# Will this change to a Trainium2 kernel pass its check?

The kernel runs 3 model parts in a row (gptneo, difft, gpt2xl) on the 8 cores of one Trainium2 chip. It is written with Tile and Bass and kept as a source tree under src/, which a build step joins into one file. The check builds it, runs it in the instruction-level simulator with the race detector on, and compares the outputs with a reference. The source before the change passes.

## The change

~~~diff
--- a/src/difft/config.py
+++ b/src/difft/config.py
@@ -9,13 +9,13 @@
     return OWN * len(CHUNKS[c])
 def first_slot(c):
     return OWN if c == "a" else 0
-_AT = {"a": dict(rd0="d.fa", h01="g.db", o1="d.fa", dn1="d.qb", mid1="d.fa", h0="g.ub", qkv="g.ub", att="g.db", o="g.db", mid="g.db", up="d.fa", dn="d.fa", fin="d.qb", out="d.ub", out1="end"),
+_AT = {"a": dict(rd0="d.fa", h01="g.db", o1="d.fa", dn1="d.qb", mid1="d.fa", h0="g.ub", qkv="g.ub", att="g.db", o="g.db", mid="g.db", up="d.fa", dn="d.fa", fin="d.qb", out="x.a", out1="end"),
        "b": dict(rd0="d.ub", h01="d.qb", o1="x.a", dn1="x.f", mid1="d.ub", h0="d.fa", qkv="d.qb", att="d.qb", o="d.ab", mid="x.a", up="d.ub", dn="d.db", fin="x.f", out="end", out1="end")}
 def _per_chunk(name, size, first, last):
     return {f"d.{name}.{c}": (size(c), _AT[c].get(first, first), _AT[c].get(last, last)) for c in CHUNKS}
 BUFFERS = {
-    "d.wqkv": (KD * 576 * 2, "g.ub", "d.qb"),
-    "d.wo": (2 * D * 2, "g.ub", "d.ab"),
+    "d.wqkv": (KD * 576 * 2, "g.fa", "d.qb"),
+    "d.wo": (2 * D * 2, "g.fa", "d.ab"),
     "d.wgu": (KD * 2 * HID * 2, "g.ub", "d.ub"),
     "d.wdn": (KF * D * 2, "g.ub", "d.db"),
     "d.cols": (24 * 4, "g.qa", "x.a"),
--- a/src/gpt2xl/config.py
+++ b/src/gpt2xl/config.py
@@ -14,9 +14,9 @@
     "x.cols": (91 * 4, "g.qa", "end"),
     "x.cols.rows": (256, "load", "g.qa"),
     "x.mask": (4, "load", "x.a"),
-    "x.raw": (B * 512, "g.db", "d.fa"),
-    "x.kT": (2 * B * PITCH * 2, "d.fa", "x.a"),
-    "x.v": (B * 256 * 2, "d.qb", "x.a"),
+    "x.raw": (B * 512, "g.db", "d.qb"),
+    "x.kT": (2 * B * PITCH * 2, "d.qb", "x.a"),
+    "x.v": (B * 256 * 2, "d.ab", "x.a"),
     "x.qz": (6 * ZPITCH * 2, "d.qb", "x.a"),
     "x.x3": (SLOTS * 2, "d.qb", "x.a"),
     "x.hs": (SLOTS * 2, "d.qb", "x.a"),
@@ -37,6 +37,7 @@
     "x.rd": (8 * SLOTS * 2, "d.db", "end"),
     "x.y": (SLOTS * 2, "end", "end"),
     "x.rows": (D * 2, "end", "end"),
+    "x.all": (8 * D * 2, "end", "end"),
 }
 EXCHANGES = {
     "x.h0": ("tokens", "x.hs", "x.h", KD, OWN, 1),
--- a/src/gpt2xl/ffn.py
+++ b/src/gpt2xl/ffn.py
@@ -1,7 +1,9 @@
+from src.common.evac import evac
 from src.common.matmul import weights_still
 from src.common.norm import blocks
+from src.common.transpose import turn
 from src.common.types import ACTF, BF16
-from src.gpt2xl.config import B, D, HID, KD, KF, OWN
+from src.gpt2xl.config import B, D, HID, KD, KF, OWN, OWNERS
 from src.gpt2xl.oproj import partial
 from src.gpt2xl.qkv import sequences
 def up(ctx):
@@ -17,7 +19,15 @@
     w, hid, rows = ctx.xw["dn"], ctx.arena["x.hid"], dict(blocks(HID))
     yield from partial(ctx, "x.d", range(KF), lambda k, d, n: w(k)[:, d * 128 : d * 128 + n], lambda k: hid[0 : rows[k], k, :])
 def finish(ctx):
-    y = ctx.arena.new("x.y", [128, KD, OWN], BF16)
+    a, nc, n = ctx.arena, ctx.nc, OWN
+    y, rows, every = a.new("x.y", [128, KD, n], BF16), a.new("x.rows", [n, D], BF16), a.new("x.all", [n, 8, D], BF16)
+    exchange = ctx.mesh.open("x.all", [every])
     yield from ctx.ex["x.d"].sums(y)
-    ctx.nc.vector.tensor_add(out=y[:], in0=y[:], in1=ctx.arena["x.x1"][:])
+    nc.vector.tensor_add(out=y[:], in0=y[:], in1=a["x.x1"][:])
+    for d0, d1 in ((0, 8), (8, 12)):
+        evac(ctx, rows[:, d0 * 128 : d1 * 128].rearrange("p (b r) -> p b r", r=128), turn(ctx, [y[:, d, :] for d in range(d0, d1)], 128, n))
+    evac(ctx, rows[:, 1536:D], turn(ctx, [y[0:64, 12, :]], 64, n)[:, 0, :])
+    exchange.gather(0, rows[:])
+    exchange.wait(nc.sync, 0)
+    nc.sync.dma_start(out=ctx.outs[2].rearrange("(r j) d -> j r d", j=n), in_=every[:, 0:OWNERS, :])
 
--- a/src/gpt2xl/load.py
+++ b/src/gpt2xl/load.py
@@ -43,9 +43,8 @@
         for pair in range(2):
             bank = turn(ctx, [raw[:, j, 2 * pair : 2 * pair + 2, :].rearrange("p h e -> p (h e)") for j in range(STAGE)], 128, 128)
             evac(ctx, kT[:, pair, n * STAGE : (n + 1) * STAGE, 0:PAST], bank, on="act")
-            yield True
+        yield True
 def values(ctx):
-    ctx.nc.vector.memset(ctx.arena.new("x.qz", [128, 2, 3, ZPITCH], BF16)[:], 0.0)
     ctx.xv = []
     for b in range(0, B, STAGE):
         ctx.xv.append(ctx.arena.piece("x.v", b * 512, [128, STAGE, 4, 64], BF16))
--- a/src/gpt2xl/qkv.py
+++ b/src/gpt2xl/qkv.py
@@ -1,7 +1,7 @@
 from src.common.matmul import weights_still
 from src.common.norm import blocks, mean_f32, mean_of, norm, spread
 from src.common.types import ALU, BF16, F32
-from src.gpt2xl.config import B, D, EPS, GROUP, KD, OWN, OWNERS, PAST, QKV, SCALE
+from src.gpt2xl.config import B, D, EPS, GROUP, KD, OWN, OWNERS, PAST, QKV, SCALE, ZPITCH
 def first_norm(ctx):
     a, nc, n = ctx.arena, ctx.nc, OWN
     x3, h = a.new("x.x3", [128, KD, n], BF16), ctx.ex["x.h0"]
@@ -21,7 +21,8 @@
 def qkv(ctx):
     a, nc = ctx.arena, ctx.nc
     qT, vT = a.new("x.qT", [128, 2, B], F32), a.new("x.vT", [128, 2, B], F32)
-    kT, qz = a["x.kT"], a["x.qz"]
+    kT, qz = a["x.kT"], a.new("x.qz", [128, 2, 3, ZPITCH], BF16)
+    nc.vector.memset(qz[:], 0.0)
     def done(m, bank):
         what, pair = m
         bias = ctx.x(f"b_{what}", pair)
--- a/src/gptneo/config.py
+++ b/src/gptneo/config.py
@@ -7,8 +7,8 @@
     return 128 * len(CHUNKS[c])
 def slots(c):
     return OWN * len(CHUNKS[c])
-_AT = {"a": dict(sum="g.fa", o1="g.ob", dn1="g.ub", qkv="g.qa", att="g.qb", o="g.qb", mid="g.qb", up="g.fa", dn="g.fa", fin="g.ub", out="d.ub", out1="end"),
-       "b": dict(sum="g.db", o1="g.fa", dn1="d.fa", qkv="g.qb", att="g.ob", o="g.ob", mid="g.fa", up="g.ub", dn="g.db", fin="d.fa", out="d.ub", out1="end")}
+_AT = {"a": dict(mid1="g.ob", sum="g.fa", o1="g.ob", dn1="g.ub", qkv="g.qa", att="g.qb", o="g.qb", mid="g.qb", up="g.fa", dn="g.fa", fin="g.ub", out="x.a", out1="end"),
+       "b": dict(mid1="g.fa", sum="g.db", o1="g.fa", dn1="d.fa", qkv="g.qb", att="g.ob", o="g.ob", mid="g.fa", up="g.ub", dn="g.db", fin="d.fa", out="x.a", out1="end")}
 def _per_chunk(name, size, first, last):
     return {f"g.{name}.{c}": (size(c), _AT[c].get(first, first), _AT[c].get(last, last)) for c in CHUNKS}
 BUFFERS = {
@@ -33,8 +33,8 @@
     **_per_chunk("qT", lambda c: HEADS * tokens(c) * 2, "qkv", "att"),
     **_per_chunk("mixT", lambda c: HEADS * tokens(c) * 2, "att", "o"),
     **_per_chunk("so", lambda c: KD * tokens(c) * 2, "o", "o1"),
-    **_per_chunk("ro", lambda c: KD * tokens(c) * 2, "o", "mid"),
-    **_per_chunk("yo", lambda c: KD * slots(c) * 2, "mid", "mid"),
+    **_per_chunk("ro", lambda c: KD * tokens(c) * 2, "o", "mid1"),
+    **_per_chunk("yo", lambda c: KD * slots(c) * 2, "mid", "mid1"),
     **_per_chunk("x1", lambda c: KD * slots(c) * 4, "mid", "fin"),
     **_per_chunk("hs", lambda c: KD * slots(c) * 2, "mid", "up"),
     **_per_chunk("hag", lambda c: KD * tokens(c) * 2, "mid", "up"),
--- a/src/schedule.py
+++ b/src/schedule.py
@@ -27,56 +27,53 @@
 def g_qa(c):
     weave(g_qkv.qkv(c, "a"), (prepare(c), 4, 1))
 def g_qb(c):
-    weave(g_qkv.qkv(c, "b"), (chain(g_attn.attention(c, "a"), g_oproj.project(c, "a")), 1, 0.8), (g_oproj.middle(c, "a"), 12, 1))
+    weave(g_qkv.qkv(c, "b"), (chain(g_attn.attention(c, "a"), g_oproj.project(c, "a")), 1, 0.8))
 def g_ob(c):
     run(g_load.weights_down(c))
-    run(g_attn.attention(c, "b"), g_oproj.project(c, "b"))
+    weave(g_attn.attention(c, "b"), (g_oproj.middle(c, "a"), 1, 1.3))
+    run(g_oproj.project(c, "b"))
 def g_fa(c):
-    weave(chain(g_ffn.up(c, "a"), g_ffn.down(c, "a")), (g_oproj.middle(c, "b"), 8, 2.5), (g_finish.sums(c, "a"), 27, 4))
+    d_load.weights1(c)
+    weave(chain(g_ffn.up(c, "a"), g_ffn.down(c, "a")), (g_oproj.middle(c, "b"), 9, 2.5), (g_finish.sums(c, "a"), 27, 4))
 def g_ub(c):
-    c.stream.gate(c.ex["g.d.a"].exchange.got[3])
-    d_load.weights1(c)
+    weave(g_ffn.up(c, "b"), (g_finish.finish(c, "a"), 4, 1), (d_qkv.qkv(c, "a"), 11, 1.2))
+    c.stream.gate(c.ex["d.h0.a"].exchange.got[1])
     d_load.weights2(c)
-    weave(g_ffn.up(c, "b"), (g_finish.finish(c, "a"), 5, 1), (d_qkv.qkv(c, "a"), 13, 1.2))
 def g_db(c):
     x_load.raw_keys(c)
     weave(g_ffn.down(c, "b"), (chain(d_attn.attention(c, "a"), d_oproj.project(c, "a")), 1, 0.9), (d_oproj.middle(c, "a"), 13, 1), (g_finish.sums(c, "b"), 12, 3))
 def d_fa(c):
-    weave(chain(d_ffn.up(c, "a"), d_ffn.down(c, "a"), x_load.keys(c)), (g_finish.finish(c, "b"), 1, 3))
+    weave(chain(d_ffn.up(c, "a"), d_ffn.down(c, "a")), (g_finish.finish(c, "b"), 1, 2))
 def d_qb(c):
     c.stream.gate(c.ex["d.h0.b"].exchange.got[1])
     x_load.weights1(c)
+    main = chain(d_qkv.qkv(c, "b"), x_load.keys(c), x_qkv.qkv(c))
+    weave(main, (chain(d_finish.finish(c, "a"), x_qkv.first_norm(c)), 6, 1), (d_attn.attention(c, "b"), 5, 2))
+def d_ab(c):
     x_load.values(c)
-    c.x_att = x_attn.attention(c)
-    main = chain(d_qkv.qkv(c, "b"), x_qkv.qkv(c), part(c.x_att, 6))
-    weave(main, (chain(d_finish.finish(c, "a"), x_qkv.first_norm(c)), 6, 1), (d_attn.attention(c, "b"), 5, 2.2))
-def d_ab(c):
     run(d_oproj.project(c, "b"))
 def x_a(c):
-    weave(chain(c.x_att, x_oproj.project(c)), (d_oproj.middle(c, "b"), 2, 2))
+    c.out = [Output(c, 0, f"g.nat.{k}", g_config.slots(k), g_config.D) for k in "ab"] + [Output(c, 1, "d.nat.a", d_config.slots("a"), d_config.D)]
+    turns = [o.turn(c.arena[y], o.width) for o, y in zip(c.out, ("g.y.a", "g.y.b", "d.y.a"))]
+    weave(chain(x_attn.attention(c), x_oproj.project(c)), (d_oproj.middle(c, "b"), 4, 2), (chain(*turns), 1, 1))
 def d_ub(c):
+    c.out_sent = output.send(c, "first", c.out)
     c.stream.gate(c.ex["d.h1.b"].exchange.got[1])
     x_load.weights2(c)
     x_load.weights3(c)
-    c.out = [Output(c, 0, f"g.nat.{k}", g_config.slots(k), g_config.D) for k in "ab"] + [Output(c, 1, "d.nat.a", d_config.slots("a"), d_config.D)]
-    turns = [o.turn(c.arena[y], o.width) for o, y in zip(c.out, ("g.y.a", "g.y.b", "d.y.a"))]
-    weave(d_ffn.up(c, "b"), (x_oproj.middle(c), 3, 2), (chain(*turns), 2, 0.7))
-    c.out_sent = output.send(c, "first", c.out)
+    weave(d_ffn.up(c, "b"), (x_oproj.middle(c), 3, 2))
 def d_db(c):
-    run(d_ffn.down(c, "b"))
     tiles = [token_tiles(c, 0, g_config.CHUNKS[k], g_config.OWN) for k in "ab"] + [token_tiles(c, 1, d_config.CHUNKS["a"], d_config.OWN)]
     output.store(c, "first", c.out, c.out_sent, tiles)
+    run(d_ffn.down(c, "b"))
 def x_f(c):
     weave(chain(x_ffn.up(c), x_ffn.down(c)), (d_finish.finish(c, "b"), 8, 4))
 def end(c):
-    y1, y2 = Output(c, 1, "d.nat.b", d_config.slots("b"), d_config.D), Output(c, 2, "x.rows", x_config.OWN, x_config.D)
+    y1 = Output(c, 1, "d.nat.b", d_config.slots("b"), d_config.D)
     run(y1.turn(c.arena["d.y.b"], y1.width))
+    sent = output.send(c, "last", [y1])
     run(x_ffn.finish(c))
-    run(y2.turn(c.arena["x.y"], y2.width))
-    sent = output.send(c, "last", [y1, y2])
-    rows = c.outs[2].rearrange("(r j) d -> r j d", j=x_config.OWN)
-    last = [(slice(0, x_config.OWN), x_config.OWNERS, rows)]
-    output.store(c, "last", [y1, y2], sent, [token_tiles(c, 1, d_config.CHUNKS["b"], d_config.OWN), last])
+    output.store(c, "last", [y1], sent, [token_tiles(c, 1, d_config.CHUNKS["b"], d_config.OWN)])
 PHASES = [
     ("load", ("g.h0.a", "g.h0.b"), lambda c: start(c)),
     ("g.qa", (), lambda c: g_qa(c)),
~~~

## Review

The first question is which files make up src/, so that the memory arena, the stream gates, the exchanges and the output code can be located.

~~~text
$ wc -l src/*
    1 src/NAME
  206 src/build.py
   50 src/common/arena.py
   18 src/common/consts.py
   32 src/common/ctx.py
   17 src/common/evac.py
   75 src/common/exchange.py
   29 src/common/matmul.py
   58 src/common/norm.py
   23 src/common/order.py
   32 src/common/output.py
   23 src/common/rank0.py
   14 src/common/rsqrt.py
   50 src/common/shared.py
   21 src/common/softmax.py
   44 src/common/stream.py
    6 src/common/transpose.py
    8 src/common/types.py
   28 src/common/vectors.py
   40 src/difft/attn.py
   57 src/difft/config.py
   25 src/difft/ffn.py
    7 src/difft/finish.py
   41 src/difft/load.py
   18 src/difft/oproj.py
   43 src/difft/qkv.py
   43 src/gpt2xl/attn.py
   48 src/gpt2xl/config.py
   22 src/gpt2xl/ffn.py
   52 src/gpt2xl/load.py
   39 src/gpt2xl/oproj.py
   40 src/gpt2xl/qkv.py
   36 src/gptneo/attn.py
   59 src/gptneo/config.py
   18 src/gptneo/ffn.py
   11 src/gptneo/finish.py
   36 src/gptneo/load.py
   21 src/gptneo/oproj.py
   45 src/gptneo/qkv.py
   16 src/main.py
  105 src/schedule.py
 1557 total
~~~

The listing showed src/common/arena.py at 50 lines. The next question is how the arena places a buffer from its first and last phase names.

~~~text
$ cat -n src/common/arena.py | sed -n '1,50p'
1	import random
2	from src.common.types import size_of
3	LINE = 64
4	def _place(names, spans):
5	    placed, offsets = [], {}
6	    for name in names:
7	        size, lo, hi = spans[name]
8	        spot = 0
9	        for start, end in sorted((o, o + n) for o, n, a, b in placed if a <= hi and lo <= b):
10	            if spot + size <= start:
11	                break
12	            spot = max(spot, end)
13	        placed.append((spot, size, lo, hi))
14	        offsets[name] = spot
15	    return offsets, max(o + n for o, n, _, _ in placed)
16	def pack(buffers, order, tries=60):
17	    at, spans = {s: n for n, s in enumerate(order)}, {}
18	    for name, (size, first, last) in buffers.items():
19	        spans[name] = (-(-size // LINE) * LINE, at[first], at[last])
20	        assert at[first] <= at[last], name
21	    need = max(sum(n for n, lo, hi in spans.values() if lo <= s <= hi) for s in range(len(order)))
22	    draw, names = random.Random(1), sorted(spans, key=lambda b: (-spans[b][0], b))
23	    best = _place(names, spans)
24	    for _ in range(tries):
25	        if best[1] > need:
26	            noise = {b: spans[b][0] * (spans[b][2] - spans[b][1] + 1) ** draw.uniform(0, 1) * draw.uniform(0.5, 1.5) for b in names}
27	            best = min(best, _place(sorted(names, key=lambda b: -noise[b]), spans), key=lambda r: r[1])
28	    return best
29	class Arena:
30	    def __init__(self, pool, buffers, order):
31	        self.pool, self.buffers, self.tiles = pool, buffers, {}
32	        self.offsets, self.used = pack(buffers, order)
33	    def new(self, name, shape, dtype):
34	        free = size_of(dtype)
35	        for n in shape[1:]:
36	            free *= n
37	        assert free <= self.buffers[name][0], (name, free, self.buffers[name])
38	        assert name not in self.tiles, name
39	        self.tiles[name] = self.pool.tile(list(shape), dtype, name=name.replace(".", "_"), offset=self.offsets[name])
40	        return self.tiles[name]
41	    def piece(self, name, at, shape, dtype):
42	        free = size_of(dtype)
43	        for n in shape[1:]:
44	            free *= n
45	        assert at + free <= self.buffers[name][0], (name, at, free)
46	        key = f"{name}.{at}"
47	        self.tiles[key] = self.pool.tile(list(shape), dtype, name=key.replace(".", "_"), offset=self.offsets[name] + at)
48	        return self.tiles[key]
49	    def __getitem__(self, name):
50	        return self.tiles[name]
~~~

The arena places buffers by inclusive phase spans, and pool tiles are made at fixed offsets, one for a buffer by new or several in a buffer by piece (arena.py lines 4-15, 39 and 47). The change moves middle, weights1 and output work across phase borders. The question is how src/common/exchange.py counts, waits on and reuses semaphores per phase.

~~~text
$ cat -n src/common/exchange.py | sed -n '1,75p'
1	from contextlib import contextmanager
2	from src.common.types import GROUPS
3	RING = 8
4	IN_FLIGHT = 2
5	class Exchange:
6	    def __init__(self, mesh, name, tiles):
7	        self.mesh, self.name, self.tiles, self.waited, self.arrived, self.got = mesh, name, tiles, False, {}, {}
8	        ctx = mesh.ctx
9	        self.ready = ctx.tc.alloc_semaphore(f"ready_{name}", fresh=True)
10	        with mesh.section(f"open_{name}", [t[:] for t in tiles]):
11	            signal = ctx.nc.gpsimd.remote_sem_update_broadcast(self.ready, mesh.signalled, release=[t[:] for t in tiles], bir_kernel_barrier=GROUPS if mesh.first else None)
12	        self.all_ready = signal.ins.remote_sem_inc()
13	        mesh.signals += signal.ins.local_sem_inc()
14	        mesh.first = False
15	    def _send(self, piece, send, **pattern):
16	        mesh, tile = self.mesh, self.tiles[piece]
17	        mesh.retire()
18	        arrived = mesh.ctx.tc.alloc_semaphore(f"got_{self.name}_{piece}", fresh=True)
19	        slot = mesh.slot()
20	        local = mesh.sent[slot]
21	        with mesh.section(f"send_{self.name}_{piece}", [tile[:], send]):
22	            if not self.waited:
23	                mesh.ctx.nc.gpsimd.wait_ge(self.ready, self.all_ready)
24	            go = mesh.ctx.nc.gpsimd.remote_dma_broadcast_einops(tile[:], send, arrived, local, **pattern)
25	        self.waited, self.arrived[piece] = True, (arrived, go.ins.remote_sem_inc())
26	        self.got[piece] = self.arrived[piece]
27	        mesh.counts[slot] += go.ins.local_sem_inc()
28	        mesh.flying.append((mesh.phase, f"{self.name}_{piece}", slot, mesh.counts[slot], send))
29	    def scatter(self, piece, send):
30	        self._send(piece, send, rearrange="R p S f -> S p R f")
31	    def gather(self, piece, send):
32	        self._send(piece, send, repeat="R p f -> S p R f")
33	    def wait(self, engine, piece):
34	        if piece in self.arrived:
35	            (sem, count), tile = self.arrived.pop(piece), self.tiles[piece][:]
36	            self.mesh.await_(engine, f"{self.name}_{piece}", sem, count, tile)
37	class Mesh:
38	    def __init__(self, ctx):
39	        self.ctx, self.first, self.count, self.phase, self.flying, self.owed = ctx, True, 0, 0, [], []
40	        self.signals, self.signalled = 0, ctx.tc.alloc_semaphore("signalled")
41	        self.ring = [ctx.tc.alloc_semaphore(f"step_{i}") for i in range(RING)]
42	        self.sent, self.counts, self.sends = [ctx.tc.alloc_semaphore(f"sent_{i}") for i in range(RING)], [0] * RING, 0
43	    def _step(self):
44	        self.count += 1
45	        return self.ring[self.count % RING]
46	    def slot(self):
47	        self.sends += 1
48	        while any(f[2] == self.sends % RING for f in self.flying):
49	            self.retire(len(self.flying) - 1)
50	        return self.sends % RING
51	    @contextmanager
52	    def section(self, name, tensors):
53	        step = self._step()
54	        with self.ctx.tc.tile_critical(name=name, done={(step, 1): tensors}):
55	            yield
56	            self.ctx.nc.gpsimd.nop().then_inc(step, 1)
57	    def await_(self, engine, name, sem, count, tensor):
58	        step = self._step()
59	        with self.ctx.tc.tile_critical(name=f"wait_{name}", done={(step, 1): [tensor]}):
60	            engine.clobber_nop([engine.lower_ap(tensor)])
61	            engine.wait_ge(sem, count).then_inc(step, 1)
62	    def retire(self, keep=IN_FLIGHT):
63	        while self.flying and (len(self.flying) > keep or self.flying[0][0] < self.phase):
64	            _, name, slot, count, send = self.flying.pop(0)
65	            self.await_(self.ctx.nc.gpsimd, f"sent_{name}", self.sent[slot], count, send)
66	    def next_phase(self):
67	        self.retire(len(self.flying))
68	        self.phase += 1
69	    def close(self):
70	        self.retire(0)
71	        with self.section("close", []):
72	            for sem, count in (*self.owed, (self.signalled, self.signals)):
73	                self.ctx.nc.gpsimd.wait_ge(sem, count)
74	    def open(self, name, tiles):
75	        return Exchange(self, name.replace(".", "_"), tiles)
~~~

An Exchange opens one fresh ready semaphore and one fresh got semaphore per piece (exchange.py lines 9 and 18). The gptneo middle step of chunk a moves from g.qb to g.ob in the change. The question is the full list of gptneo buffers with their first and last phases, against which the moved accesses can be compared.

~~~text
$ cat -n src/gptneo/config.py | sed -n '1,59p'
1	T, D, HEADS, E, HID = 640, 2048, 2, 128, 1024
2	KD, KF = D // 128, HID // 128
3	EPS, SCALE = 1e-5, 0.0884
4	CHUNKS = {"a": (0, 1), "b": (2, 3, 4)}
5	OWN = 16
6	def tokens(c):
7	    return 128 * len(CHUNKS[c])
8	def slots(c):
9	    return OWN * len(CHUNKS[c])
10	_AT = {"a": dict(sum="g.fa", o1="g.ob", dn1="g.ub", qkv="g.qa", att="g.qb", o="g.qb", mid="g.qb", up="g.fa", dn="g.fa", fin="g.ub", out="d.ub", out1="end"),
11	       "b": dict(sum="g.db", o1="g.fa", dn1="d.fa", qkv="g.qb", att="g.ob", o="g.ob", mid="g.fa", up="g.ub", dn="g.db", fin="d.fa", out="d.ub", out1="end")}
12	def _per_chunk(name, size, first, last):
13	    return {f"g.{name}.{c}": (size(c), _AT[c].get(first, first), _AT[c].get(last, last)) for c in CHUNKS}
14	BUFFERS = {
15	    "g.wq": (KD * HEADS * E * 2, "load", "g.qb"),
16	    "g.wk": (KD * HEADS * E * 2, "load", "g.qb"),
17	    "g.wv": (KD * HEADS * E * 2, "load", "g.qb"),
18	    "g.wo": (HEADS * D * 2, "load", "g.ob"),
19	    "g.wup": (KD * HID * 2, "load", "g.ub"),
20	    "g.wdn": (KF * D * 2, "g.ob", "g.db"),
21	    "g.cols1": (32 * 4, "load", "load"),
22	    "g.cols1.rows": (256, "load", "load"),
23	    "g.cols.rows": (256, "load", "g.qa"),
24	    "g.cols": (72 * 4, "g.qa", "d.fa"),
25	    "g.kT": (HEADS * T * 2, "g.qa", "g.ob"),
26	    "g.v": (5 * HEADS * E * 2, "g.qa", "g.ob"),
27	    "g.xT": (KD * 80 * 4, "g.qa", "g.fa"),
28	    "g.xmean": (80 * 4, "g.qa", "g.fa"),
29	    "g.own": (D * 2, "load", "g.qa"),
30	    "g.xn": (D * 2, "load", "g.qa"),
31	    **_per_chunk("h0s", lambda c: KD * slots(c) * 2, "load", "g.qb"),
32	    **_per_chunk("h0", lambda c: KD * tokens(c) * 2, "load", "qkv"),
33	    **_per_chunk("qT", lambda c: HEADS * tokens(c) * 2, "qkv", "att"),
34	    **_per_chunk("mixT", lambda c: HEADS * tokens(c) * 2, "att", "o"),
35	    **_per_chunk("so", lambda c: KD * tokens(c) * 2, "o", "o1"),
36	    **_per_chunk("ro", lambda c: KD * tokens(c) * 2, "o", "mid"),
37	    **_per_chunk("yo", lambda c: KD * slots(c) * 2, "mid", "mid"),
38	    **_per_chunk("x1", lambda c: KD * slots(c) * 4, "mid", "fin"),
39	    **_per_chunk("hs", lambda c: KD * slots(c) * 2, "mid", "up"),
40	    **_per_chunk("hag", lambda c: KD * tokens(c) * 2, "mid", "up"),
41	    **_per_chunk("hid", lambda c: KF * tokens(c) * 2, "up", "dn"),
42	    **_per_chunk("sd", lambda c: KD * tokens(c) * 2, "dn", "dn1"),
43	    **_per_chunk("rd", lambda c: KD * tokens(c) * 2, "dn", "fin"),
44	    **_per_chunk("y", lambda c: KD * slots(c) * 2, "sum", "out"),
45	    **_per_chunk("nat", lambda c: D * 2, "out", "out1"),
46	}
47	EXCHANGES = {}
48	for _c in CHUNKS:
49	    EXCHANGES[f"g.h0.{_c}"] = ("tokens", f"g.h0s.{_c}", f"g.h0.{_c}", KD, slots(_c), 2)
50	    EXCHANGES[f"g.o.{_c}"] = ("sums", f"g.so.{_c}", f"g.ro.{_c}", KD, slots(_c), 2)
51	    EXCHANGES[f"g.h1.{_c}"] = ("tokens", f"g.hs.{_c}", f"g.hag.{_c}", KD, slots(_c), 2)
52	    EXCHANGES[f"g.d.{_c}"] = ("sums", f"g.sd.{_c}", f"g.rd.{_c}", KD, slots(_c), 4)
53	_ALL = ("core_a", "core_b", "hbm")
54	SHARDS = {
55	    **{f"gptneo_w_{n}": (None, _ALL) for n in ("q", "k", "v", "up")},
56	    "gptneo_w_o": (_ALL, None),
57	    "gptneo_w_down": (_ALL, None),
58	    "gptneo_b_up": (_ALL,),
59	}
~~~

Arena spans are inclusive, so a buffer used one phase past its last name may share bytes with a later tile (arena.py line 9). The question is the list of difft buffers with first and last phases, including d.nat, d.y and those that output and weights1 use.

~~~text
$ cat -n src/difft/config.py | sed -n '1,57p'
1	T, D, HID, E, VE = 512, 1536, 512, 96, 192
2	KD, KF = D // 128, HID // 128
3	EPS, SCALE, OUT_SCALE, LAM0 = 1e-5, 0.102062073, 0.4, 0.6
4	CHUNKS = {"a": (0,), "b": (1, 2, 3)}
5	OWN = 16
6	def tokens(c):
7	    return 128 * len(CHUNKS[c])
8	def slots(c):
9	    return OWN * len(CHUNKS[c])
10	def first_slot(c):
11	    return OWN if c == "a" else 0
12	_AT = {"a": dict(rd0="d.fa", h01="g.db", o1="d.fa", dn1="d.qb", mid1="d.fa", h0="g.ub", qkv="g.ub", att="g.db", o="g.db", mid="g.db", up="d.fa", dn="d.fa", fin="d.qb", out="d.ub", out1="end"),
13	       "b": dict(rd0="d.ub", h01="d.qb", o1="x.a", dn1="x.f", mid1="d.ub", h0="d.fa", qkv="d.qb", att="d.qb", o="d.ab", mid="x.a", up="d.ub", dn="d.db", fin="x.f", out="end", out1="end")}
14	def _per_chunk(name, size, first, last):
15	    return {f"d.{name}.{c}": (size(c), _AT[c].get(first, first), _AT[c].get(last, last)) for c in CHUNKS}
16	BUFFERS = {
17	    "d.wqkv": (KD * 576 * 2, "g.ub", "d.qb"),
18	    "d.wo": (2 * D * 2, "g.ub", "d.ab"),
19	    "d.wgu": (KD * 2 * HID * 2, "g.ub", "d.ub"),
20	    "d.wdn": (KF * D * 2, "g.ub", "d.db"),
21	    "d.cols": (24 * 4, "g.qa", "x.a"),
22	    "d.cols.rows": (256, "load", "g.qa"),
23	    "d.raw": (768 + 384, "load", "g.qa"),
24	    "d.trig": (4 * 2 * 48 * 2, "load", "d.qb"),
25	    "d.gh": (VE * 4, "g.qa", "d.ab"),
26	    "d.cut": (4, "g.qa", "d.ab"),
27	    "d.kT": (2 * T * 2, "g.ub", "d.ab"),
28	    "d.v": (4 * VE * 2, "g.ub", "d.ab"),
29	    **_per_chunk("h0s", lambda c: KD * slots(c) * 2, "h0", "h01"),
30	    **_per_chunk("h0", lambda c: KD * tokens(c) * 2, "h0", "qkv"),
31	    **_per_chunk("h0n", lambda c: KD * tokens(c) * 2, "qkv", "qkv"),
32	    **_per_chunk("qT", lambda c: 2 * tokens(c) * 2, "qkv", "att"),
33	    **_per_chunk("mixT", lambda c: 2 * tokens(c) * 2, "att", "o"),
34	    **_per_chunk("so", lambda c: KD * tokens(c) * 2, "o", "o1"),
35	    **_per_chunk("ro", lambda c: KD * tokens(c) * 2, "o", "mid"),
36	    **_per_chunk("yo", lambda c: KD * slots(c) * 2, "mid", "mid"),
37	    **_per_chunk("x1", lambda c: KD * slots(c) * 4, "mid", "fin"),
38	    **_per_chunk("hs", lambda c: KD * slots(c) * 2, "mid", "mid1"),
39	    **_per_chunk("hag", lambda c: KD * tokens(c) * 2, "mid", "up"),
40	    **_per_chunk("hid", lambda c: KF * tokens(c) * 2, "up", "dn"),
41	    **_per_chunk("sd", lambda c: KD * tokens(c) * 2, "rd0", "dn1"),
42	    **_per_chunk("rd", lambda c: KD * tokens(c) * 2, "rd0", "fin"),
43	    **_per_chunk("y", lambda c: KD * slots(c) * 2, "fin", "end"),
44	    **_per_chunk("nat", lambda c: D * 2, "out", "out1"),
45	}
46	EXCHANGES = {}
47	for _c in CHUNKS:
48	    EXCHANGES[f"d.h0.{_c}"] = ("tokens", f"d.h0s.{_c}", f"d.h0.{_c}", KD, slots(_c), 2)
49	    EXCHANGES[f"d.o.{_c}"] = ("sums", f"d.so.{_c}", f"d.ro.{_c}", KD, slots(_c), 2)
50	    EXCHANGES[f"d.h1.{_c}"] = ("tokens", f"d.hs.{_c}", f"d.hag.{_c}", KD, slots(_c), 2)
51	    EXCHANGES[f"d.d.{_c}"] = ("sums", f"d.sd.{_c}", f"d.rd.{_c}", KD, slots(_c), 2)
52	_ALL = ("core_a", "core_b", "hbm")
53	SHARDS = {
54	    **{f"difft_w_{n}": (None, _ALL) for n in ("q", "k", "v", "mgate", "mup")},
55	    "difft_w_o": (_ALL, None),
56	    "difft_w_mdown": (_ALL, None),
57	}
~~~

Spans: gptneo ro and yo of chunk a gain g.ob, y lasts to out (config.py lines 36-44); difft nat follows out. Hazards: packing, g_ob middle readers, x.all gather on few partitions, outs[2] written by all cores, the early weights1 load, step ring reuse. The question is what rank0.send opens and owes.

~~~text
$ cat -n src/common/rank0.py | sed -n '1,23p'
1	from concourse.libnrt import PhysicalAddress, get_dma_mask_from_physical, logical_to_physical_core_id
2	from src.common.types import CORES
3	CORE_IDS, NODE = 512, 128
4	ENGINES = 8
5	def route(arm):
6	    rank = arm.logical % CORES
7	    target = logical_to_physical_core_id(arm.logical - rank, arm.node_id_4)
8	    mask = get_dma_mask_from_physical(int(arm) % NODE, target)
9	    engines = [e for e in range(16) if mask >> e & 1][:ENGINES]
10	    assert len(engines) == ENGINES
11	    return rank, PhysicalAddress.from_phys(target, node_id=arm.node_id_4), sum(1 << e for e in engines)
12	def send(mesh, name, blocks):
13	    nc = mesh.ctx.nc
14	    arrived = mesh.ctx.tc.alloc_semaphore(f"rank0_{name}", fresh=True)
15	    local = mesh.ctx.tc.alloc_semaphore(f"rank0_sent_{name}")
16	    tensors = [t for recv, rows in blocks for t in (recv[:, :, :], rows)]
17	    with mesh.section(f"rank0_{name}", tensors):
18	        for arm in nc.gpsimd.switch_core_id(n=CORE_IDS):
19	            rank, target, engines = route(arm)
20	            for recv, rows in blocks:
21	                nc.gpsimd.remote_dma(recv[rank, :, :], rows, arrived, local, pid=target.pnc, routing_id=target.rid, dma_engine_mask=engines)
22	    mesh.owed.append((local, ENGINES * len(blocks)))
23	    return arrived, CORES * ENGINES * len(blocks)
~~~

The rank0 send can still read its rows after the section ends, and its local semaphore is waited for at close (rank0.py line 22, exchange.py lines 69-73), so a reuse of the nat bytes before then would be a hazard. The new weave counts decide which step is traced first, so a read can precede its send. The question is how chain, run, part and weave in src/common/order.py interpret the pair of numbers given with each woven generator.

~~~text
$ cat -n src/common/order.py | sed -n '1,23p'
1	def run(*stages):
2	    for stage in stages:
3	        for _ in stage:
4	            pass
5	def weave(main, *sides):
6	    due = [float(start) for _, start, _ in sides]
7	    open_ = [True] * len(sides)
8	    for unit, _ in enumerate(main, 1):
9	        for n, (stage, _, every) in enumerate(sides):
10	            while open_[n] and unit >= due[n]:
11	                open_[n] = next(stage, None) is not None
12	                due[n] += every
13	    for n, (stage, _, _) in enumerate(sides):
14	        if open_[n]:
15	            run(stage)
16	def chain(*stages):
17	    for stage in stages:
18	        yield from stage
19	def part(stage, units):
20	    for _ in range(units):
21	        if next(stage, None) is None:
22	            return
23	        yield True
~~~

Order.py lines 5-15 advance each side as often as it is due and run the rest after main, and exchange.py line 34 skips a wait whose send is not yet traced, so the weave counts matter. The question is how many steps norm yields, where it sends, and which PSUM it holds.

~~~text
$ cat -n src/common/norm.py | sed -n '1,58p'
1	from src.common.rsqrt import rsqrt
2	from src.common.types import ACTF, ALU, AXIS, BF16, F32
3	def blocks(count):
4	    return [(k, min(128, count - 128 * k)) for k in range(-(-count // 128))]
5	def spread(column, n):
6	    return column.unsqueeze(2).broadcast_to([column.shape[0], column.shape[1], n])
7	def over_blocks(row, k):
8	    return row.unsqueeze(1).broadcast_to([row.shape[0], k, row.shape[1]])
9	def column_sums(ctx, x, count, n):
10	    bank = ctx.mm("st")[:, 0:n]
11	    todo = blocks(count)
12	    for k, p in todo:
13	        ctx.nc.tensor.matmul(bank, lhsT=ctx.arena["c.ones16"][0:p, :], rhs=x[0:p, k, :], start=k == 0, stop=k == len(todo) - 1)
14	    return bank
15	def parts(count, k0=0, k1=None):
16	    full, rest = divmod(count, 128)
17	    k1 = full + bool(rest) if k1 is None else k1
18	    return [(128, slice(k0, min(k1, full)))] + ([(rest, slice(full, full + 1))] if rest and k1 > full else [])
19	def rsqrt_of(ctx, sums, count, eps):
20	    return rsqrt(ctx, sums, eps, 1.0 / count)
21	def mean_of(ctx, x16, count, n, plus=None):
22	    mean = ctx.small.tile([128, n], F32, name="mean", tag="mean", bufs=2)
23	    sums = column_sums(ctx, x16, count, n)
24	    if plus is None:
25	        ctx.nc.vector.tensor_scalar_mul(out=mean[:], in0=sums, scalar1=1.0 / count)
26	    else:
27	        ctx.nc.vector.scalar_tensor_tensor(out=mean[:], in0=sums, scalar=1.0 / count, in1=plus, op0=ALU.mult, op1=ALU.add)
28	    return mean
29	def norm(ctx, out, x, count, n, eps, gain, bias=None, mean=None):
30	    nc, k = ctx.nc, -(-count // 128)
31	    c = x
32	    if mean is not None:
33	        c = ctx.sums.tile([128, k, n], F32, name="centred", tag="centred")
34	        for p, ks in parts(count):
35	            nc.vector.tensor_tensor(out=c[0:p, ks, :], in0=x[0:p, ks, :], in1=over_blocks(mean[0:p, :], ks.stop - ks.start), op=ALU.subtract)
36	    sq = ctx.sums.tile([128, k, n], BF16, name="squares", tag="squares")
37	    for p, ks in parts(count):
38	        nc.scalar.activation(out=sq[0:p, ks, :], in_=c[0:p, ks, :], func=ACTF.Square)
39	    yield True
40	    r = rsqrt_of(ctx, column_sums(ctx, sq, count, n), count, eps)
41	    scaled = ctx.sums.tile([128, k, n], F32, name="scaled", tag="scaled")
42	    for piece in range(out.pieces):
43	        k0, k1 = out.span(piece)
44	        for p, ks in parts(count, k0, k1):
45	            own = out.own(piece)[0:p, ks.start - k0 : ks.stop - k0, :]
46	            part = scaled[0:p, ks, :]
47	            nc.vector.tensor_tensor(out=part, in0=c[0:p, ks, :], in1=over_blocks(r[0:p, :], ks.stop - ks.start), op=ALU.mult)
48	            nc.vector.tensor_tensor(out=own if bias is None else part, in0=part, in1=spread(gain[0:p, ks], n), op=ALU.mult)
49	            if bias is not None:
50	                nc.vector.tensor_tensor(out=own, in0=part, in1=spread(bias[0:p, ks], n), op=ALU.add)
51	        out.send(piece)
52	def mean_f32(ctx, out, x, count, n):
53	    nc = ctx.nc
54	    total = ctx.small.tile([128, n], F32, name="block_sum", tag="block_sum", bufs=2)
55	    nc.vector.tensor_reduce(out=total[:], in_=x.rearrange("p k n -> p n k"), axis=AXIS.X, op=ALU.add)
56	    bank = ctx.mm("st")[:, 0:n]
57	    nc.tensor.matmul(bank, lhsT=ctx.arena["c.ones"][:], rhs=total[:], start=True, stop=True)
58	    nc.vector.tensor_scalar_mul(out=out, in0=bank, scalar1=1.0 / count)
~~~

Exchange.py line 34 waits solely for a traced send, so the step count of the gptneo finish of chunk a ahead of d_qkv in g.ub is needed. The question is which yields, loops, pool tiles and sends stand in the gptneo generators, finish and attention included.

~~~text
$ grep -rnE 'yield|ctx\.(mm|tp|tiny|work|small|sums|ex)|^def |weights_still|range\(' src/gptneo
src/gptneo/config.py:6:def tokens(c):
src/gptneo/config.py:8:def slots(c):
src/gptneo/config.py:12:def _per_chunk(name, size, first, last):
src/gptneo/attn.py:6:def attention(ctx, c):
src/gptneo/attn.py:10:    units = [(h, n, i, max(0, i - 2)) for h in range(HEADS) for n, i in enumerate(CHUNKS[c])]
src/gptneo/attn.py:15:        s = ctx.mm("at")
src/gptneo/attn.py:25:        pT = ctx.work.tile([128, 4, 128], BF16, name="pT", tag="pT")
src/gptneo/attn.py:26:        evac(ctx, pT[:, 0:keys, :], turn(ctx, [probs[u][:, j * 128 : (j + 1) * 128] for j in range(keys)], 128, 128))
src/gptneo/attn.py:31:            mixes[h] = ctx.mm()
src/gptneo/attn.py:32:        for j in range(j0, i + 1):
src/gptneo/attn.py:36:    yield from pipeline(units, (scores, 0), (turn_probs, 2), (mix, 3))
src/gptneo/finish.py:5:def sums(ctx, c):
src/gptneo/finish.py:6:    yield from ctx.ex[f"g.d.{c}"].sums(ctx.arena.new(f"g.y.{c}", [128, KD, slots(c)], BF16))
src/gptneo/finish.py:7:def finish(ctx, c):
src/gptneo/finish.py:11:    yield from norm(ctx, ctx.ex[f"d.h0.{c}"], y[:, 0 : difft.KD, first : first + m], difft.D, m, difft.EPS, ctx.d("g_a"))
src/gptneo/ffn.py:2:from src.common.matmul import weights_still
src/gptneo/ffn.py:5:def up(ctx, c):
src/gptneo/ffn.py:11:    yield from weights_still(ctx, [(f, 128) for f in range(KF)], range(KD), lambda k, f: ctx.gw["up"](k)[:, f * 128 : (f + 1) * 128], ctx.ex[f"g.h1.{c}"], n, done, lead=3, pieces=2)
src/gptneo/ffn.py:12:def down(ctx, c):
src/gptneo/ffn.py:14:    sums = ctx.ex[f"g.d.{c}"]
src/gptneo/ffn.py:16:        evac(ctx, sums.out(d), bank.rearrange("p (s n) -> p s n", s=8))
src/gptneo/ffn.py:18:    yield from weights_still(ctx, [(d, 128) for d in range(KD)], range(KF), lambda k, d: ctx.gw["dn"](k)[:, d * 128 : (d + 1) * 128], lambda k: hid[:, k, :], n, done)
src/gptneo/load.py:7:def rows(ctx):
src/gptneo/load.py:9:    x = ctx.ins["gptneo_x"].rearrange("(g r i) d -> g r i d", g=5, r=8)
src/gptneo/load.py:10:    ctx.stream.load(own, [(own[g * 16 : g * 16 + 16, :], x[g, ctx.mine(1, 1), :, :].rearrange("r i d -> (r i) d")) for g in range(5)], (ctx.nc.sync, ctx.nc.scalar))
src/gptneo/load.py:11:def _panels(ctx, name, rows, cols, per, src):
src/gptneo/load.py:13:    yield from w.loads(ctx.stream, [(slice(0, cols), ctx.ins[src])])
src/gptneo/load.py:14:def weights1(ctx):
src/gptneo/load.py:17:        yield from _panels(ctx, n, D, HEADS * E, 8, f"gptneo_w_{n}")
src/gptneo/load.py:18:def weights2(ctx):
src/gptneo/load.py:19:    yield from _panels(ctx, "o", HEADS * E, D, 2, "gptneo_w_o")
src/gptneo/load.py:20:def weights_up(ctx):
src/gptneo/load.py:21:    yield from _panels(ctx, "up", D, HID, 4, "gptneo_w_up")
src/gptneo/load.py:22:def weights_down(ctx):
src/gptneo/load.py:23:    yield from _panels(ctx, "dn", HID, D, 2, "gptneo_w_down")
src/gptneo/load.py:24:def columns(ctx):
src/gptneo/load.py:26:def more_columns(ctx):
src/gptneo/load.py:28:def residual(ctx):
src/gptneo/load.py:31:    for k in range(0, KD, 8):
src/gptneo/load.py:32:        bank = turn(ctx, [own[:, (k + j) * 128 : (k + j + 1) * 128] for j in range(8)], 80, 128)
(64 lines in all)
~~~

Norm yields once and sends after it (norm.py lines 39-51), so the g.ub finish of chunk a, whose one yield source the grep showed at finish.py line 11, ends soon after unit 4, ahead of unit 11. The question is how attention b reads its inputs.

~~~text
$ cat -n src/difft/attn.py | sed -n '1,40p'
1	from src.common.evac import evac
2	from src.common.norm import rsqrt_of
3	from src.common.softmax import add_mask, exp_rows, pipeline
4	from src.common.transpose import turn
5	from src.common.types import ACTF, ALU, BF16
6	from src.difft.config import CHUNKS, E, EPS, OUT_SCALE, VE, tokens
7	def attention(ctx, c):
8	    nc, a = ctx.nc, ctx.arena
9	    kT, v, qT = a["d.kT"], a["d.v"], a[f"d.qT.{c}"]
10	    mixT = a.new(f"d.mixT.{c}", [E, 2, tokens(c)], BF16)
11	    probs, turned, mixed = {}, {}, {}
12	    def scores(u):
13	        n, g = u
14	        keys, maps = g + 1, []
15	        for m in range(2):
16	            s = ctx.mm("at")
17	            nc.tensor.matmul(s[:, 0 : keys * 128], lhsT=qT[:, m, n * 128 : (n + 1) * 128], rhs=kT[:, m, 0 : keys * 128], start=True, stop=False)
18	            add_mask(ctx, s[:, g * 128 : keys * 128], a["c.causal"], True)
19	            maps.append(exp_rows(ctx, s[:, 0 : keys * 128]))
20	        (e0, inv0), (e1, inv1) = maps
21	        nc.vector.tensor_scalar(out=e1, in0=e1, scalar1=inv1, scalar2=a["d.cut"][:], op0=ALU.mult, op1=ALU.mult)
22	        nc.vector.scalar_tensor_tensor(out=e0, in0=e0, scalar=inv0, in1=e1, op0=ALU.mult, op1=ALU.subtract)
23	        probs[u] = e0
24	    def turn_probs(u):
25	        keys = u[1] + 1
26	        turned[u] = ctx.work.tile([128, 4, 128], BF16, name="pT", tag="pT")
27	        evac(ctx, turned[u][:, 0:keys, :], turn(ctx, [probs[u][:, j * 128 : (j + 1) * 128] for j in range(keys)], 128, 128))
28	    def mix(u):
29	        keys, m = u[1] + 1, ctx.mm()[:, 0:VE]
30	        for j in range(keys):
31	            nc.tensor.matmul(m, lhsT=turned[u][:, j, :], rhs=v[:, j, :], start=j == 0, stop=j == keys - 1)
32	        sq, total = ctx.work.tile([128, VE], BF16, name="mix_sq", tag="mix_sq", bufs=1), ctx.tiny("mix_ss")
33	        nc.scalar.activation(out=sq[:], in_=m, func=ACTF.Square, accum_out=total[:])
34	        r = rsqrt_of(ctx, total[:], VE, EPS)
35	        nc.vector.tensor_scalar_mul(out=r, in0=r, scalar1=OUT_SCALE)
36	        mixed[u] = ctx.work.tile([128, 2, E], BF16, name="mixn", tag="mixn")
37	        nc.vector.scalar_tensor_tensor(out=mixed[u][:].rearrange("p h e -> p (h e)"), in0=m, scalar=r, in1=a["d.gh"][:], op0=ALU.mult, op1=ALU.mult)
38	    def turn_mix(u):
39	        evac(ctx, mixT[:, :, u[0] * 128 : (u[0] + 1) * 128], turn(ctx, [mixed[u][:, h, :] for h in range(2)], 128, E))
40	    yield from pipeline(list(enumerate(CHUNKS[c])), (scores, 0), (turn_probs, 2), (mix, 3), (turn_mix, 5))
~~~

Attention b of difft starts at unit 5 of d.qb and repeats every 2 units in place of 2.2, beside d_qkv b, keys and x_qkv. The question is after how many units src/difft/qkv.py has written the q, k and v of the groups which that attention reads.

~~~text
$ cat -n src/difft/qkv.py | sed -n '1,43p'
1	from src.common.evac import evac
2	from src.common.matmul import tokens_still
3	from src.common.transpose import turn
4	from src.common.types import ALU, BF16, F32
5	from src.difft.config import CHUNKS, E, KD, OWN, SCALE, T, VE, tokens
6	def rotate(ctx, g, bank):
7	    nc, trig = ctx.nc, ctx.arena["d.trig"]
8	    view = bank.rearrange("p (h two a) -> p h two a", h=4, two=2)
9	    cos = trig[:, 0, g, :].unsqueeze(1).unsqueeze(1).broadcast_to([128, 4, 2, 48])
10	    sin = trig[:, 1, g, :].unsqueeze(1).broadcast_to([128, 4, 48])
11	    by_cos = ctx.sums.tile([128, 4, 2, 48], F32, name="by_cos", tag="centred")
12	    by_sin = ctx.sums.tile([128, 4, 2, 48], F32, name="by_sin", tag="scaled")
13	    out = ctx.work.tile([128, 4, 2, 48], BF16, name="turned", tag="turned")
14	    nc.vector.tensor_tensor(out=by_cos[:], in0=view, in1=cos, op=ALU.mult)
15	    nc.vector.tensor_tensor(out=by_sin[:, :, 0, :], in0=view[:, :, 1, :], in1=sin, op=ALU.mult)
16	    nc.vector.tensor_tensor(out=by_sin[:, :, 1, :], in0=view[:, :, 0, :], in1=sin, op=ALU.mult)
17	    nc.vector.tensor_tensor(out=out[:, :, 0, :], in0=by_cos[:, :, 0, :], in1=by_sin[:, :, 0, :], op=ALU.subtract)
18	    nc.vector.tensor_tensor(out=out[:, :, 1, :], in0=by_cos[:, :, 1, :], in1=by_sin[:, :, 1, :], op=ALU.add)
19	    return out[:].rearrange("p h two a -> p h (two a)")
20	def qkv(ctx, c):
21	    a, nc = ctx.arena, ctx.nc
22	    if c == "a":
23	        a.new("d.kT", [E, 2, T], BF16)
24	        a.new("d.v", [128, 4, VE], BF16)
25	    qT = a.new(f"d.qT.{c}", [E, 2, tokens(c)], BF16)
26	    rows = a.new(f"d.h0n.{c}", [128, KD, tokens(c)], BF16)
27	    h0 = ctx.ex[f"d.h0.{c}"]
28	    for p in range(h0.pieces):
29	        (k0, k1), view = h0.span(p), h0.received(p)
30	        for j in range(len(CHUNKS[c])):
31	            out = rows[:, k0:k1, j * 128 : (j + 1) * 128].rearrange("p k (r i) -> p r k i", r=8)
32	            (nc.vector.tensor_copy if (j + p) % 2 else nc.scalar.copy)(out=out, in_=view[:, :, :, j * OWN : (j + 1) * OWN])
33	    for j, g in enumerate(CHUNKS[c]):
34	        def done(col, bank):
35	            if col:
36	                evac(ctx, a["d.v"][:, g, :], bank)
37	                return
38	            turned = rotate(ctx, g, bank)
39	            view = turn(ctx, [turned[:, h, :] for h in range(4)], 128, E)
40	            evac(ctx, qT[:, :, j * 128 : (j + 1) * 128], view[:, 0:2, :], scale=SCALE)
41	            evac(ctx, a["d.kT"][:, :, g * 128 : (g + 1) * 128], view[:, 2:4, :])
42	        yield from tokens_still(ctx, lambda k: rows[:, k, j * 128 : (j + 1) * 128], 128, range(KD), [(0, 2 * VE, "mm"), (2 * VE, VE, "at")],
43	                     lambda k, col: ctx.dw["qkv"](k)[:, col : col + (VE if col else 2 * VE)], done)
~~~

The unit counts of weights_still in g.ub and of tokens_still in d.qb bear on what has been traced when a side begins there. The question is when src/common/matmul.py yields, when it opens its mm bank, and whether the bank is held across a yield.

~~~text
$ cat -n src/common/matmul.py | sed -n '1,29p'
1	UNIT = 8
2	def weights_still(ctx, outs, ks, weight, moving, n, done, kind="mm", lead=0, pieces=1, unit=UNIT):
3	    count, ks = 0, list(ks)
4	    cut = len(ks) // pieces
5	    groups = [outs[:lead]] * bool(lead) + [[o] for o in outs[lead:]]
6	    for group in groups:
7	        banks = [ctx.mm(kind) for _ in group]
8	        for piece in range(pieces if len(group) > 1 else 1):
9	            part = ks[piece * cut : (piece + 1) * cut] if len(group) > 1 else ks
10	            for (m, rows), bank in zip(group, banks):
11	                for k in part:
12	                    ctx.nc.tensor.matmul(bank[0:rows, 0:n], lhsT=weight(k, m), rhs=moving(k), start=k == ks[0], stop=k == ks[-1])
13	                    count += 1
14	                    if k != ks[-1] and count % unit == 0:
15	                        yield True
16	                if part[-1] == ks[-1]:
17	                    done(m, bank[0:rows, 0:n])
18	                    if count % unit == 0:
19	                        yield True
20	def tokens_still(ctx, tokens, rows, ks, cols, weight, done):
21	    banks = {c: ctx.mm(kind) for c, _, kind in cols}
22	    for i, k in enumerate(ks):
23	        for c, width, _ in cols:
24	            ctx.nc.tensor.matmul(banks[c][0:rows, 0:width], lhsT=tokens(k), rhs=weight(k, c), start=i == 0, stop=i == len(ks) - 1)
25	        if i % 4 == 3 and i < len(ks) - 1:
26	            yield True
27	    for c, width, _ in cols:
28	        done(c, banks[c][0:rows, 0:width])
29	    yield True
~~~

Matmul.py lines 20-29 show three units per token chunk, so d_qkv b of d.qb ends at unit 9, where the third attention step falls; lines 7-19 hold mm banks across yields. Open and unread: gpt2xl attention, softmax, the packer's resulting size and the partition rule of the broadcast. The question is whether the changed kernel passes.

## Verdict

1. The change moves gptneo middle a, early difft weights, gpt2xl keys and values, and output sends; a new gather takes x.rows out of the last rank-0 send.
2. Lifetimes: ro.a and yo.a now reach g.ob, so.a already did; g.y reaches x.a, the nat buffers of the first send run x.a to end, d.nat.b is in end alone. raw, kT and v match their new phases.
3. Exchange.py line 34 drops a wait traced before its send. In g.ub, finish starts at unit 4 and norm yields once, before d_qkv at 11. In d.qb, main gains keys before x_qkv, so the x.h0 send stays ahead.
4. Difft qkv b completes chunks at units 3, 6 and 9 (three yields each, matmul.py lines 20-29). Attention steps fall at 5, 7 and 9, and unit 9 is counted after done, so its inputs are traced.
5. PSUM: up's three lead banks cover 3 x 16 / 8 = 6 units, released before unit 11.
6. Gates: got is fresh. The stores wait on sends traced earlier, so a cycle is unlikely.
7. Open: the packer's final size, the 8-partition broadcast, and all cores writing outs[2]. Each is likely harmless; the packing risk weighs most.

Forecast: passes.

## The check

~~~text
tile_stack_gptneo_difft_gpt2xl.py: 39 modules, 1399 lines
Relative error of output 0 in the simulator: 4.757e-03
Relative error of output 1 in the simulator: 6.747e-03
Relative error of output 2 in the simulator: 8.115e-03
1 passed
~~~

## What the pass rests on

The check passed, with relative errors of 4.757e-03, 6.747e-03 and 8.115e-03. The new gather is read by a sync DMA on each core, and one wait in finish stands between arrival and that read. The question is whether the kernel fails once that wait alone is removed, and under which message.

In finish of src/gpt2xl/ffn.py, exchange.wait(nc.sync, 0) makes sync wait on the got semaphore until the rows of all 8 cores have arrived in x.all, and await_ in exchange.py lists the tile as done at that point. The send section's step count comes from a gpsimd nop that does not wait for arrivals. Without the wait, the output DMA is ordered after the send section but not after remote writes, so it should read x.all while rows are missing or still landing.

~~~diff
--- a/src/gpt2xl/ffn.py
+++ b/src/gpt2xl/ffn.py
@@ -28,6 +28,5 @@
         evac(ctx, rows[:, d0 * 128 : d1 * 128].rearrange("p (b r) -> p b r", r=128), turn(ctx, [y[:, d, :] for d in range(d0, d1)], 128, n))
     evac(ctx, rows[:, 1536:D], turn(ctx, [y[0:64, 12, :]], 64, n)[:, 0, :])
     exchange.gather(0, rows[:])
-    exchange.wait(nc.sync, 0)
     nc.sync.dma_start(out=ctx.outs[2].rearrange("(r j) d -> j r d", j=n), in_=every[:, 0:OWNERS, :])
 
~~~

The build should succeed and the run should fail at the output DMA that reads x.all, likely with the race detector's RaceCondition between it and a remote write, or else with an uninitialized read of x_all.

~~~text
tile_stack_gptneo_difft_gpt2xl.py: 39 modules, 1398 lines
E   concourse.bass_interp.WorkerRaceCondition: Worker process crashed during simulation: 1 (exit code 1), 2 (exit code 1), 3 (exit code 1), 4 (exit code 1), 5 (exit code 1), 6 (exit code 1), 8 (exit code 1)
E   Worker 1 raised bass_rust.RaceCondition: Multi-core race on x_all_7645: prior op issued by core 0, current op issued by core 0 (detected on core 0)
E   READ(x_all_7645) without proper synchronization with prior op WRITE(x_all_7645) that updates got_x_all_0 to 2, but this READ only waited on got_x_all_0 >= 0. The current op is SDMA packets on HWDGE queue of SP (qSPDynamicHW) engines 0,1,2,3,4,5,6,7 (#120 on engine 0).
E   Prior Instruction I-7687 :  PL RemoteDMABroadcastHostgenTriggerAnt wait:S[Activation_88]>=220 out=[dt.bfloat16@x_all_7645_set:[[12800, 8], [1, 12800]]] in=[dt.bfloat16@x_rows_7644_set:[[1600, 8], [1, 1600]]] contiguous_bytes=3200 remote_sem=199 remote_sem_name=got_x_all_0 local_sem_update=SyncUpdate(sync_type='semaphore', id=127, ant_name='sent_1', update_mode='sem-add-imm', update_value=16, update_reg=None) src_stride_d=0 src_stride_i=262144 src_stride_j=0 dst_stride_s=3200 dst_stride_i=262144 dst_stride_j=0 dim_i=8 dim_j=1 dst_shared=False cce=0 cce_dtype=0 replica_group_size=8 port_peer_only=False  layer=timed_kernel
E   Current Instruction I-7690 :  SP DMACopy wait:S[DMAHW7_88]>=64 out=[dt.bfloat16@out_2_set:[[1600, 8], [12800, 6], [1, 1600]]] in=[dt.bfloat16@x_all_7645_set:[[12800, 8], [1600, 6], [1, 1600]]] queue=qSPDynamicHW mode=Copy oob_is_err=True cce_op=AluOpType.bypass single_packet=False ant_dge_precooked=True  update:S[DMAHW7_88]+=16 layer=timed_kernel
E   Prior WRITE AP: PhysicalAccessPattern(ap=[[12800, 8], [1, 1600]], offset=0, dtype=dt.bfloat16, dynamic_ap_info=None, memref='x_all_7645', memsetref='x_all_7645_set', shape_register=None, bass_ap=None)
E   Current READ AP: PhysicalAccessPattern(ap=[[12800, 8], [1600, 6], [1, 1600]], offset=0, dtype=dt.bfloat16, dynamic_ap_info=None, memref='x_all_7645', memsetref='x_all_7645_set', shape_register=None, bass_ap=None)
E   Shadow view of prior WRITE:3110
E   Shadow view of current READ:3111
E   Prior Instruction Traceback:
E     File "test_sim_stack_gptneo_difft_gpt2xl.py", line 1161, in test_tile_stack_gptneo_difft_gpt2xl
E       _rtest()
E     File "test_sim_stack_gptneo_difft_gpt2xl.py", line 867, in test_tile_stack_gptneo_difft_gpt2xl
E       _ret = tile_stack_gptneo_difft_gpt2xl_kernel(tc, ins, outs)
E     File "src/main.py:16, in tile_stack_gptneo_difft_gpt2xl_kernel
E       schedule__trace(ctx)
E     File "src/schedule.py:100, in schedule__trace
E       phase(ctx)
E     File "src/schedule.py:92, in <lambda>
E       ("end", (), lambda c: schedule__end(c)),
E     File "src/schedule.py:75, in schedule__end
E       common_order__run(gpt2xl_ffn__finish(c))
E     File "src/common/order.py:3, in common_order__run
E       for _ in stage:
E     File "src/gpt2xl/ffn.py:30, in gpt2xl_ffn__finish
E       exchange.gather(0, rows[:])
E     File "src/common/exchange.py:32, in gather
E       self._send(piece, send, repeat="R p f -> S p R f")
E     File "src/common/exchange.py:24, in _send
E       go = mesh.ctx.nc.gpsimd.remote_dma_broadcast_einops(tile[:], send, arrived, local, **pattern)
E     File "concourse/bass.py", line 830, in remote_dma_broadcast_einops
E   Current Instruction Traceback:
E     File "test_sim_stack_gptneo_difft_gpt2xl.py", line 1161, in test_tile_stack_gptneo_difft_gpt2xl
E       _rtest()
E     File "test_sim_stack_gptneo_difft_gpt2xl.py", line 867, in test_tile_stack_gptneo_difft_gpt2xl
E       _ret = tile_stack_gptneo_difft_gpt2xl_kernel(tc, ins, outs)
E     File "src/main.py:16, in tile_stack_gptneo_difft_gpt2xl_kernel
E       schedule__trace(ctx)
E     File "src/schedule.py:100, in schedule__trace
...
E     File "src/gpt2xl/ffn.py:31, in gpt2xl_ffn__finish
E       nc.sync.dma_start(out=ctx.outs[2].rearrange("(r j) d -> j r d", j=n), in_=every[:, 0:gpt2xl_config__OWNERS, :])
E   caused by RuntimeError: in instruction I-7690: OpDebugInfo(OpDebugInfoData { op_name: None, tensorizer_id: None, filename: Some("tile_stack_gptneo_difft_gpt2xl.py"), lineno: Some(993), bass_funcname: Some("gpt2xl_ffn__finish"), kernel_name: Some("test_tile_stack_gptneo_difft_gpt2xl:timed_kernel"), 
E   (The other workers' errors are in this exception's `raised`, and on stderr.)
1 failed
~~~

## Why

In finish of src/gpt2xl/ffn.py, every core's gather writes x.all and adds to got_x_all_0, and exchange.wait(nc.sync, 0) stands on sync ahead of the DMA from x.all to outs[2]. With that wait the check passed; with it alone removed, worker 1 raised RaceCondition on x_all: the DMA on the SP queue had waited only for got_x_all_0 >= 0, while the prior write, issued by core 0 itself, updates it to 2. The runs do not isolate the moved phases, the buffer spans or the weave counts. In these runs the output DMA that reads a gathered tile held with a wait on sync for that tile's arrival semaphore ahead of it, and raced once that wait was gone.

Read before the verdict: src/common/arena.py:1-50, src/common/exchange.py:1-75, src/gptneo/config.py:1-59, src/difft/config.py:1-57, src/common/rank0.py:1-23, src/common/order.py:1-23, src/common/norm.py:1-58, src/difft/attn.py:1-40, src/difft/qkv.py:1-43, src/common/matmul.py:1-29.
